# Will this change to a Trainium2 kernel pass its check?

The kernel runs 3 model parts in a row (gpt2xl, stablelm, starcoder3) on the 8 cores of one Trainium2 chip. It is written with Tile and Bass and kept as a source tree under src/, which a build step joins into one file. The check builds it, runs it in the instruction-level simulator with the race detector on, and compares the outputs with a reference. The source before the change passes.

## The change

~~~diff
--- a/src/common/consts.py
+++ b/src/common/consts.py
@@ -12,6 +12,10 @@
     g.affine_select(m.mask_kq, m.mask_kq, [[1, 128]], ALU.is_ge, NEVER, base=0, channel_multiplier=-1)
     g.memset(m.ones, 1.0)
     g.memset(m.minus_half, -0.5)
+    g.memset(m.V[:, :, :, 64:65], 1.0)
+    for t in m.KTr:
+        m.nc.scalar.copy(t[64:65, :, :].rearrange("p s t -> p (s t)").rearrange("p (n e) -> p n e", e=128),
+                         m.ones[64:65, :].unsqueeze(1).to_broadcast([1, 12, 128]))
 def rows(queue, stage, vector, at, n):
     full = n // 128
     queue.dma_start(stage[at:at + full, :], vector[0:full * 128].rearrange("(r c) -> r c", c=128))
--- a/src/common/lines.py
+++ b/src/common/lines.py
@@ -13,6 +13,10 @@
                 continue
             self.seen[mark[0].name] = mark[1]
             self.e.wait_ge(mark[0].sem, mark[1])
+    def mark(self):
+        return self, self.n, self.part
+    def settle(self):
+        self.wait(self.mark())
 class Section:
     def __init__(self, m, serial):
         self.m, self.ends, self.serial = m, {}, serial
--- a/src/gpt2xl/front.py
+++ b/src/gpt2xl/front.py
@@ -6,31 +6,32 @@
 def run(m):
     with section(m, "front") as s:
         x = [loads.x(m, s, b) for b in range(3)]
-        w = {n: loads.heads(m, s, dst, "w_" + n) for n, dst in (("v", m.wv), ("q", m.wq), ("k", m.wk))}
-        m.nc.vector.memset(m.KTr[0][64:65, :, :], 1.0)
-        m.nc.vector.memset(m.KTr[1][64:65, :, :], 1.0)
-        m.nc.vector.memset(m.V[:, :, :, 64:65], 1.0)
-        stage, bv = vectors.second(m, s)
-        centred, turned, x_free, xhat_free, used = {}, {}, {}, {}, 0
+        m.pid = m.nc.sync.partition_id()
+        w = {"V": loads.heads(m, s, m.wv, "w_v")}
+        stage, bv = vectors.of_heads(m, s)
+        w["Q"] = loads.heads(m, s, m.wq, "w_q")
+        centred, turned, x_free, xhat_free, used, cols = {}, {}, {}, {}, 0, None
         for step in ORDER:
             b = int(step[1])
             if step[0] == "C":
                 if b > 2:
                     x.append(loads.x(m, s, b, *x_free[b - 3]))
                 centred[b], x_free[b] = norm1.centre(m, s, b, x[b], (xhat_free.get(b - 2),))
+                if b == 0:
+                    w["K"] = loads.heads(m, s, m.wk, "w_k")
                 if b == 5:
+                    vectors.rest(m, s)
                     loads.big(m, s)
                 continue
             if step[0] == "T":
                 turned[b], xhat_free[b] = norm1.turn(m, s, b, centred[b])
                 continue
             bank, used = m.bank[4 + used % 4], used + 1
-            if step == "V0":
-                cols = consts.turned(m, s, m.stage1b, m.cols1, 26, 37, m.bank[7], stage)
             if step[0] == "V":
-                qkv.values(m, s, b, bank, w["v"], bv, *turned[b])
-            else:
-                ready = [mark for i in range(3) for mark in turned[3 * b + i]]
-                wt, dst, bias = (m.wq, m.QT, 52) if step[0] == "Q" else (m.wk, m.KTr, 54)
-                qkv.heads(m, s, wt, dst, bias, b, int(step[2]), bank, w[step[0].lower()], cols, *ready)
+                qkv.values(m, s, b, bank, w["V"], bv, *turned[b])
+                continue
+            cols = cols or consts.turned(m, s, m.stage1b, m.cols1, 26, 4, bank, stage)
+            ready = [mark for i in range(3) for mark in turned[3 * b + i]]
+            wt, dst, bias = (m.wq, m.QT, 26) if step[0] == "Q" else (m.wk, m.KTr, 28)
+            qkv.heads(m, s, wt, dst, bias, b, int(step[2]), bank, w[step[0]], cols, *ready)
 
--- a/src/gpt2xl/norm2.py
+++ b/src/gpt2xl/norm2.py
@@ -14,14 +14,15 @@
     pad = [m.pool.tick(m.nc.gpsimd.memset(t[64:128, 12, :], 0.0)) for t in m.h2own]
     s.last(m.pool, *m.h2own)
     tiles = [(128 * k, c.krows(k)) for k in range(c.KT)]
-    gains, biases = columns(m, 26, 39)
+    gains, biases = columns(m, 30, 43)
     for h, (lo, hi) in enumerate(c.HALVES):
         ps = flip.transposes(m, s, m.xhat2[lo:hi, :], tiles, banks[2 * h:2 * h + 2], 9, *ready)
         dst = lambda k, t=m.h2own[h]: t[0:c.krows(k), k, :]
         flip.scaled(m, s, ps, dst, gains, biases, *pad)
     return ready
 def with_bias(m, s, loaded, ready):
-    m.pool.wait(*loaded, *ready, (m.pool, m.pool.n, m.pool.part))
+    m.pool.settle()
+    m.pool.wait(*loaded, *ready)
     mark = m.pool.tick(m.nc.gpsimd.tensor_tensor(m.xres, m.xres, m.rowd, ALU.add))
     s.last(m.pool, m.xres, m.rowd)
     return mark
--- a/src/gpt2xl/plan.py
+++ b/src/gpt2xl/plan.py
@@ -29,7 +29,8 @@
     m.rowb = p("rowb", "D", 3200, [112, c.D])
     m.rowd = p("rowd", "G", 10752, [112, c.D])
     m.stage1 = p("stage1", "H", 0, [26, 128])
-    m.stage1b = p("stage1b", "H", 256, [37, 128])
+    m.stage1b = p("stage1b", "H", 256, [4, 128])
+    m.stage1c = p("stage1c", "H", 512, [33, 128])
     m.st = [p(f"st{i}", "K", at, [128, 4, 6], F32) for i, at in enumerate((2304, 2112))]
     m.mv = [p(f"mv{i}", "K", at, [128, 4], F32) for i, at in enumerate((2400, 2208))]
     m.mx = p("mx", "K", 1760, [128, 3, 2], F32)
--- a/src/gpt2xl/project.py
+++ b/src/gpt2xl/project.py
@@ -4,8 +4,10 @@
 ALU = mybir.AluOpType
 def residual(m, s, loaded):
     g = m.nc.gpsimd
+    m.pool.settle()
     m.pool.wait(m.pool.tick(g.memset(m.xres[32:64, :], 0.0)), *loaded)
     for lo, hi in c.HALVES:
+        m.pool.settle()
         mark = m.pool.tick(g.tensor_tensor(m.xres[lo:hi, :], m.xown[lo:hi, :], m.rowb[lo:hi, :], ALU.add))
     s.last(m.pool, m.xres, m.xown, m.rowb)
     return mark
--- a/src/gpt2xl/up.py
+++ b/src/gpt2xl/up.py
@@ -2,13 +2,15 @@
 from src.common import gemm
 from src.gpt2xl import config as c
 ACT = mybir.ActivationFunctionType
-def run(m, s, half, banks):
+def run(m, s, half, banks, after_first=None):
     nc = m.nc
     for f in range(c.FT):
         r, bank = c.frows(f), banks[(c.FT * half + f) % len(banks)]
         ps = bank.f32[0:r, 0:c.HALF]
         pairs = [(m.wup[0:c.krows(k), k, 128 * f:128 * f + r], m.h2T[half][0:c.krows(k), :, k, :]) for k in range(c.KT)]
         read = gemm.chain(m, s, ps, bank, pairs)
+        if after_first and not f:
+            after_first(read)
         m.act.wait(read)
         dst = m.hid[half][0:r, f, :].rearrange("p (b o a) -> p o b a", b=3, o=8)
         mark = m.act.tick(nc.scalar.activation(dst, ps.rearrange("p (o b a) -> p o b a", o=8, b=3), ACT.Gelu_apprx_tanh,
--- a/src/gpt2xl/vectors.py
+++ b/src/gpt2xl/vectors.py
@@ -3,23 +3,30 @@
 from src.gpt2xl import config as c
 def first(m):
     m.nc.vector.memset(m.stage1, 0.0)
+    m.nc.vector.memset(m.stage1c, 0.0)
     for n, name in enumerate(("g_a", "b_a")):
         rows(m.nc.scalar, m.stage1, m.ins["gpt2xl_" + name], 13 * n, c.D)
 def heads(m, name, v):
-    at = 26 + 2 * name
+    at = 2 * name
     own = lambda lo, n: v[bass.ds(m.pid * 192 + lo, n)][None, :]
     return [(m.stage1b[at:at + 1, :], own(0, 128)), (m.stage1b[at + 1:at + 2, 0:64], own(128, 64)), (m.stage1b[at + 1:at + 2, 64:128], v[1536:1600][None, :])]
-def second(m, s):
+def of_heads(m, s):
     i = m.ins
-    mark = m.dve.tick(m.nc.vector.memset(m.stage1b, 0.0))
-    s.last(m.dve, m.stage1b)
-    parts = heads(m, 0, i["gpt2xl_b_q"]) + heads(m, 1, i["gpt2xl_b_k"])
-    parts += row_parts(m.stage1b, i["gpt2xl_g_m"], 0, c.D) + row_parts(m.stage1b, i["gpt2xl_b_m"], 13, c.D)
-    parts += row_parts(m.stage1b, i["gpt2xl_b_up"], 30, c.FF)
-    stage = m.stream.load(s, m.stage1b, parts, mark)
+    stage = m.stream.load(s, m.stage1b, heads(m, 0, i["gpt2xl_b_q"]) + heads(m, 1, i["gpt2xl_b_k"]))
     v = i["gpt2xl_b_v"]
     bv = m.stream.load(s, m.bv, [(m.bv[:, 0:192], v[bass.ds(m.pid * 192, 192)][None, :]), (m.bv[:, 192:256], v[1536:1600][None, :])])
     return stage, bv
+def rest(m, s):
+    i, parts = m.ins, []
+    for name, at, n in (("g_m", 0, c.D), ("b_m", 13, c.D), ("b_up", 26, c.FF)):
+        parts += row_parts(m.stage1c, i["gpt2xl_" + name], at, n)
+    m.stream.load(s, m.stage1c, parts)
+    parts = []
+    for name, at, n in (("stablelm_g_m", 0, 2048), ("stablelm_b_m", 16, 2048), ("starcoder3_g_a", 32, 3072), ("starcoder3_b_a", 56, 3072)):
+        parts += row_parts(m.stage2, i[name], at, n)
+    m.stream.load(s, m.stage2, parts)
+    for dst, name in ((m.cosb, "cos"), (m.sinb, "sin")):
+        m.stream.load(s, dst, [(dst, i["starcoder3_" + name][0:1, :].to_broadcast([72, 64]))])
 def row_parts(stage, v, at, n):
     full = n // 128
     parts = [(stage[at:at + full, :], v[0:full * 128].rearrange("(r c) -> r c", c=128))]
--- a/src/main.py
+++ b/src/main.py
@@ -17,7 +17,7 @@
     }
 def tile_stack_gpt2xl_stablelm_starcoder3_kernel(tc, ins, outs):
     nc = tc.nc
-    m = SimpleNamespace(tc=tc, nc=nc, outs=[o[:, :] for o in outs], arena=Arena(nc), pid=nc.partition_id())
+    m = SimpleNamespace(tc=tc, nc=nc, outs=[o[:, :] for o in outs], arena=Arena(nc), pid=None)
     m.ins = {k: v[tuple(slice(None) for _ in v.shape)] for k, v in ins.items()}
     m.bank = m.arena.bank
     tables.place(m)
--- a/src/schedule.py
+++ b/src/schedule.py
@@ -19,27 +19,27 @@
     for dst, name in names:
         m.stream.load(s, dst, tiled(dst, m.ins[name]), *after)
 def prologue(m):
+    vectors.first(m)
     consts.make(m)
-    vectors.first(m)
+    scratch = m.mixT.rearrange("p k t -> p (k t)")
+    consts.pick(m, scratch[:, 0:128].rearrange("p (r a) -> p r a", r=8))
+    constants3.pick8(m, scratch[0:64, 128:192].rearrange("p (r a) -> p r a", r=8))
+    constants3.make(m)
     consts.columns(m, m.stage1, m.cols1, 26, 0)
-def constants(m):
-    consts.pick(m, m.mixT.rearrange("p k t -> p (k t)")[:, 0:128].rearrange("p (r a) -> p r a", r=8))
-    constants3.pick8(m, m.mixT.rearrange("p k t -> p (k t)")[0:64, 128:192].rearrange("p (r a) -> p r a", r=8))
-    constants3.make(m)
-    for a, name, d in ((0, "stablelm_g_m", 2048), (16, "stablelm_b_m", 2048), (32, "starcoder3_g_a", 3072), (56, "starcoder3_b_a", 3072)):
-        consts.rows(m.nc.scalar, m.stage2, m.ins[name], a, d)
-    consts.columns(m, m.stage2, m.cols2, 80, 1)
 def gpt2xl_attention(m):
     front.run(m)
-    constants(m)
     with section(m, "own") as s:
         rows = loads.owned(m, s)
         keys3.load(m, s, m.Kn, "k_past")
+        weights(m, s, [(m.wg, "stablelm_w_gate"), (m.wu, "stablelm_w_up")])
         for t in (m.mixown, m.mix24):
             m.pool.tick(m.nc.gpsimd.memset(t[32:64, :, :], 0.0))
         s.last(m.pool, m.mixown, m.mix24)
+        m.pool.settle()
+        constants3.signed_sine(m, s)
         project.residual(m, s, rows)
-        weights(m, s, [(m.wg, "stablelm_w_gate"), (m.wu, "stablelm_w_up")])
+        consts.turned(m, s, m.stage1c, m.cols1, 30, 33, m.bank[6])
+        consts.turned(m, s, m.stage2, m.cols2, 0, 80, m.bank[7])
     state = ({}, {}, {})
     attention.run_a(m, state)
     exchanges.scatter_mix(m, 0)
@@ -54,13 +54,10 @@
     exchanges.gather_h2(m)
     with section(m, "keys") as s:
         keys3.turn(m, s, m.bank[2:6])
-    for h in range(2):
-        with section(m, f"up{h}") as s:
-            if h:
-                weights(m, s, [(m.wd2, "stablelm_w_down")])
-            read = up.run(m, s, h, m.bank[0:4])
-            if h:
-                keys3.load(m, s, m.V3, "v_past", read)
+    with section(m, "up0") as s:
+        up.run(m, s, 0, m.bank[0:4], lambda mark: (weights(m, s, [(m.wd2, "stablelm_w_down")], mark), keys3.load(m, s, m.V3, "v_past")))
+    with section(m, "up1") as s:
+        up.run(m, s, 1, m.bank[0:4])
 def block(m, b, banks, before=None):
     with section(m, f"down{b}") as s:
         if before:
@@ -80,24 +77,24 @@
         enter2.turn(m, s, centred[0], m.bank[4])
     enter2.gather(m)
     enter3.gather_residual(m)
+    exchanges.gather_y0(m, 0)
     block(m, 5, m.bank[5:8] + m.bank[0:1])
 def stablelm(m):
     with section(m, "hidden_a") as s:
-        for f in range(2):
-            hidden2.run(m, s, f, m.bank[1 + 2 * f:3 + 2 * f])
-        weights(m, s, [(m.w3[:, :, 0:384], "starcoder3_w_q")])
+        for f in range(4):
+            hidden2.run(m, s, f, m.bank[1 + 2 * (f % 2):3 + 2 * (f % 2)])
+            if not f:
+                after = m.pe.mark()
+                weights(m, s, [(m.w3[:, :, 0:384], "starcoder3_w_q"), (m.w3[:, :, 384:416], "starcoder3_w_k"), (m.w3[:, :, 416:448], "starcoder3_w_v")], after)
+                m.stream.load(s, m.b3, [(m.b3[:, a:a + n], m.ins["starcoder3_" + name][None, :]) for a, name, n in ((0, "b_q", 384), (384, "b_k", 32), (416, "b_v", 32))])
+                m.stream.load(s, m.bo3, [(m.bo3, m.ins["starcoder3_b_o"][None, :])])
     with section(m, "finish_b") as s:
         finish.run(m, s, 1, m.bank[5:8], c1.CHUNKS)
-    exchanges.gather_y0(m, 0)
     exchanges.gather_y0(m, 1)
     with section(m, "hidden_b") as s:
-        weights(m, s, [(m.w3[:, :, 384:416], "starcoder3_w_k"), (m.w3[:, :, 416:448], "starcoder3_w_v")])
-        for f in range(2, c2.FT):
-            read = hidden2.run(m, s, f, m.bank[1 + 2 * (f % 2):3 + 2 * (f % 2)])
+        for f in range(4, c2.FT):
+            hidden2.run(m, s, f, m.bank[1 + 2 * (f % 2):3 + 2 * (f % 2)])
         down2.pad(m, s)
-        weights(m, s, [(m.wo3, "starcoder3_w_o")], read)
-        m.stream.load(s, m.b3, [(m.b3[:, a:a + n], m.ins["starcoder3_" + name][None, :]) for a, name, n in ((0, "b_q", 384), (384, "b_k", 32), (416, "b_v", 32))])
-        m.stream.load(s, m.bo3, [(m.bo3, m.ins["starcoder3_b_o"][None, :])])
     with section(m, "down2_0") as s:
         down2.run(m, s, 0, m.bank[4:8])
     enter3.gather_parts(m)
@@ -107,10 +104,12 @@
 def starcoder3(m):
     with section(m, "enter3") as s:
         mark = enter3.rows(m, s, m.bank[4:8])
+        weights(m, s, [(m.wo3, "starcoder3_w_o")], mark)
         ready = enter3.centre(m, s, mark)
         h3 = enter3.turn(m, s, ready, m.bank[0])
         project3.run(m, s, h3, m.bank[1])
     project3.scatter(m)
+    m.nc.sync.dma_start(m.outs[0], m.y0all, max_dma_last_dim=1600)
     with section(m, "finish2") as s:
         down2.finish(m, s, m.bank[2:6])
     down2.output(m)
@@ -131,6 +130,5 @@
     gpt2xl_middle(m)
     gpt2xl_down(m)
     stablelm(m)
-    m.nc.sync.dma_start(m.outs[0], m.y0all)
     starcoder3(m)
 
--- a/src/stablelm/plan.py
+++ b/src/stablelm/plan.py
@@ -7,9 +7,9 @@
     m.wd2 = p("wd2", "A", 0, [128, c.FT, c.D])
     m.xhatl = p("xhatl", "F", 4096, [32, c.D])
     m.h1own = [p(f"h1own{j}", "F", 8192 + 512 * j, [128, c.KT, 16]) for j in range(2)]
-    m.h1T = p("h1T", "E", 0, [128, 16, 256])
+    m.h1T = p("h1T", "B", 0, [128, 16, 256])
     m.gained = p("gained", "F", 0, [128, 2, 256], F32)
-    m.part2 = [p(f"part2{j}", "E", 8448 + 4096 * j, [128, c.D]) for j in range(2)]
+    m.part2 = [p(f"part2{j}", "B", 8448 + 4096 * j, [128, c.D]) for j in range(2)]
     m.hid2 = p("hid2", "G", 0, [128, c.FT, c.T])
     m.silu = [p(f"silu{i}", "G", 2304 + 768 * i, [128, c.T], F32) for i in range(2)]
     m.recv2 = [p(f"recv2{j}", "F", 9600 + 4096 * j, [128, c.D]) for j in range(2)]
--- a/src/starcoder3/constants.py
+++ b/src/starcoder3/constants.py
@@ -2,12 +2,13 @@
 from src.common.consts import NEVER
 ALU = mybir.AluOpType
 AX = mybir.AxisListType
+def signed_sine(m, s):
+    g = m.nc.gpsimd
+    m.pool.wait(m.pool.tick(g.tensor_scalar(m.ss[:, 0, :], m.sinb, -1.0, None, ALU.mult)))
+    m.pool.tick(g.tensor_copy(m.ss[:, 1, :], m.sinb))
+    s.last(m.pool, m.ss, m.sinb)
 def make(m):
-    nc, i = m.nc, m.ins
-    for dst, name in ((m.cosb, "cos"), (m.sinb, "sin")):
-        nc.scalar.dma_start(dst, i["starcoder3_" + name][0:1, :].to_broadcast([72, 64]))
-    nc.gpsimd.tensor_scalar(m.ss[:, 0, :], m.sinb, -1.0, None, ALU.mult)
-    nc.gpsimd.tensor_copy(m.ss[:, 1, :], m.sinb)
+    nc = m.nc
     nc.gpsimd.memset(m.mask3, 0.0)
     nc.gpsimd.affine_select(m.mask3, m.mask3, [[0, 2], [-1, 3], [0, 12]], ALU.is_equal, NEVER, base=0, channel_multiplier=1)
 def pick8(m, stage):
--- a/src/starcoder3/plan.py
+++ b/src/starcoder3/plan.py
@@ -4,7 +4,7 @@
     p = m.arena.place
     m.KT3 = p("KT3", "A", 24576, [128, c.PAIRS, c.NJ, 128])
     m.Kn = p("Kn", "E", 0, [128, c.PAIRS, c.NJ, 128])
-    m.V3 = p("V3", "B", 0, [128, c.PAIRS, c.NJ, 128])
+    m.V3 = p("V3", "E", 0, [128, c.PAIRS, c.NJ, 128])
     m.y0odd = p("y0odd", "B", 16896, [64, 1600])
     m.w3 = p("w3", "B", 20800, [128, c.KT, 448])
     m.wo3 = p("wo3", "C", 0, [128, c.KT, 384])
@@ -16,22 +16,22 @@
     m.x3own = p("x3own", "D", 1024, [24, 384])
     m.mixc = p("mixc", "D", 18432, [128, 24, 24])
     m.h3T = p("h3T", "G", 8192, [128, c.KT, 24])
-    m.q3 = p("q3", "E", 0, [24, 448], F32)
-    m.q72 = p("q72", "E", 1792, [72, 128], F32)
-    m.kn = p("kn", "E", 2304, [3, 256], F32)
-    m.vn = p("vn", "E", 3328, [3, 256], F32)
-    m.vnb = p("vnb", "E", 4352, [3, 256])
-    m.turn = [p(f"turn{i}", "E", 4864 + 512 * i, [72, 128], F32) for i in range(2)]
+    m.q3 = p("q3", "B", 0, [24, 448], F32)
+    m.q72 = p("q72", "B", 1792, [72, 128], F32)
+    m.kn = p("kn", "B", 2304, [3, 256], F32)
+    m.vn = p("vn", "B", 3328, [3, 256], F32)
+    m.vnb = p("vnb", "B", 4352, [3, 256])
+    m.turn = [p(f"turn{i}", "B", 4864 + 512 * i, [72, 128], F32) for i in range(2)]
     m.turn += [p(f"turn{i}", "D", i * 1024, [3, 256], F32) for i in (2, 3)]
-    m.qr = p("qr", "E", 5888, [72, 128])
-    m.kr = p("kr", "E", 6144, [3, 256])
-    m.qT3 = p("qT3", "E", 6656, [128, 72])
-    m.kT3 = p("kT3", "E", 6816, [128, 2, 3])
-    m.mx3 = [p(f"mx3{i}", "E", 6848 + 160 * i, [128, 72]) for i in range(3)]
-    m.snb = p("snb", "E", 7328, [3, 72])
-    m.diag = p("diag", "E", 7488, [72, 72])
-    m.neg72 = p("neg72", "E", 7648, [72, 1], F32)
-    m.bo3 = p("bo3", "E", 7680, [1, 384])
+    m.qr = p("qr", "B", 5888, [72, 128])
+    m.kr = p("kr", "B", 6144, [3, 256])
+    m.qT3 = p("qT3", "B", 6656, [128, 72])
+    m.kT3 = p("kT3", "B", 6816, [128, 2, 3])
+    m.mx3 = [p(f"mx3{i}", "B", 6848 + 160 * i, [128, 72]) for i in range(3)]
+    m.snb = p("snb", "B", 7328, [3, 72])
+    m.diag = p("diag", "B", 7488, [72, 72])
+    m.neg72 = p("neg72", "B", 7648, [72, 1], F32)
+    m.bo3 = p("bo3", "B", 7680, [1, 384])
     m.P3 = p("P3", "G", 0, [128, c.NJ, c.NS])
     m.pnew = p("pnew", "G", 1600, [3, 72])
     m.mixT3 = p("mixT3", "G", 1792, [128, 72])
~~~

## Review

The diff moves h1T, part2, V3, q3 and other tiles between regions "E" and "B" and adds stage1c at "H" offset 512. Start from the name m.arena.place in the hunks of the plan files: where are the regions defined, how large are they, and how are overlapping tiles told apart from live ones?

~~~text
$ grep -rnE 'class Arena|def place|arena|p\(f?"[A-Za-z0-9{}]+", "[BEHK]"' src
src/main.py:4:from src.common.arena import Arena
src/main.py:20:    m = SimpleNamespace(tc=tc, nc=nc, outs=[o[:, :] for o in outs], arena=Arena(nc), pid=nc.partition_id())
src/main.py:22:    m.bank = m.arena.bank
src/starcoder3/plan.py:1:from src.common.arena import F32
src/starcoder3/plan.py:3:def place(m):
src/starcoder3/plan.py:4:    p = m.arena.place
src/starcoder3/plan.py:6:    m.Kn = p("Kn", "E", 0, [128, c.PAIRS, c.NJ, 128])
src/starcoder3/plan.py:7:    m.V3 = p("V3", "B", 0, [128, c.PAIRS, c.NJ, 128])
src/starcoder3/plan.py:8:    m.y0odd = p("y0odd", "B", 16896, [64, 1600])
src/starcoder3/plan.py:9:    m.w3 = p("w3", "B", 20800, [128, c.KT, 448])
src/starcoder3/plan.py:19:    m.q3 = p("q3", "E", 0, [24, 448], F32)
src/starcoder3/plan.py:20:    m.q72 = p("q72", "E", 1792, [72, 128], F32)
src/starcoder3/plan.py:21:    m.kn = p("kn", "E", 2304, [3, 256], F32)
src/starcoder3/plan.py:22:    m.vn = p("vn", "E", 3328, [3, 256], F32)
src/starcoder3/plan.py:23:    m.vnb = p("vnb", "E", 4352, [3, 256])
src/starcoder3/plan.py:24:    m.turn = [p(f"turn{i}", "E", 4864 + 512 * i, [72, 128], F32) for i in range(2)]
src/starcoder3/plan.py:26:    m.qr = p("qr", "E", 5888, [72, 128])
src/starcoder3/plan.py:27:    m.kr = p("kr", "E", 6144, [3, 256])
src/starcoder3/plan.py:28:    m.qT3 = p("qT3", "E", 6656, [128, 72])
src/starcoder3/plan.py:29:    m.kT3 = p("kT3", "E", 6816, [128, 2, 3])
src/starcoder3/plan.py:30:    m.mx3 = [p(f"mx3{i}", "E", 6848 + 160 * i, [128, 72]) for i in range(3)]
src/starcoder3/plan.py:31:    m.snb = p("snb", "E", 7328, [3, 72])
src/starcoder3/plan.py:32:    m.diag = p("diag", "E", 7488, [72, 72])
src/starcoder3/plan.py:33:    m.neg72 = p("neg72", "E", 7648, [72, 1], F32)
src/starcoder3/plan.py:34:    m.bo3 = p("bo3", "E", 7680, [1, 384])
src/starcoder3/plan.py:42:    m.mv3 = p("mv3", "K", 2272, [24, 4], F32)
src/starcoder3/plan.py:43:    m.cosb = p("cosb", "K", 3040, [72, 64])
src/starcoder3/plan.py:44:    m.sinb = p("sinb", "K", 3168, [72, 64])
src/starcoder3/plan.py:45:    m.ss = p("ss", "K", 3296, [72, 2, 64], F32)
src/starcoder3/plan.py:46:    m.st3 = p("st3", "K", 1952, [24, 6, 6], F32)
src/starcoder3/plan.py:47:    m.pick8 = p("pick8", "K", 3808, [64, 24])
src/starcoder3/plan.py:48:    m.mask3 = p("mask3", "K", 3872, [3, 2, 3, 12])
src/common/arena.py:21:class Arena:
src/common/arena.py:28:    def place(self, name, zone, at, shape, dtype=BF16):
src/common/lines.py:22:            self.ends.setdefault(name, [self.m.arena.whole[name], {}])[1][line.name] = (line, line.n)
src/common/tables.py:1:from src.common.arena import BF16, F32
src/common/tables.py:2:def place(m):
src/common/tables.py:3:    p = m.arena.place
src/common/tables.py:4:    m.ident = p("ident", "K", 0, [128, 128])
src/common/tables.py:7:    m.ones = p("ones", "K", 768, [128, 128])
(69 lines in all)
~~~

The grep answered in part: class Arena starts at src/common/arena.py line 21 and its place at line 28, and src/common/lines.py line 22 stores m.arena.whole[name] in ends under the tensor's name; the gpt2xl and stablelm placements were cut off. The next lines are to show the zones and their sizes.

~~~text
$ cat -n src/common/arena.py | sed -n '1,50p'
1	from concourse import mybir
2	BF16, F32 = mybir.dt.bfloat16, mybir.dt.float32
3	P = 128
4	SLAB = 212_800
5	ZONE = dict(
6	    A=0,
7	    B=41_600,
8	    C=84_800,
9	    D=129_856,
10	    E=149_824,
11	    F=166_720,
12	    G=186_688,
13	    H=202_112,
14	    K=208_512,
15	)
16	class Bank:
17	    def __init__(self, nc, n):
18	        self.f32 = nc.alloc_psum_tensor(f"bank{n}", [P, 512], F32)[:]
19	        self.bf16 = self.f32.bitcast(BF16)
20	        self.freed = ()
21	class Arena:
22	    def __init__(self, nc):
23	        self.nc = nc
24	        self.base = (nc.sbuf_base + 31) // 32 * 32
25	        self.slab = nc.alloc_sbuf_tensor("slab", [P, SLAB], mybir.dt.uint8)
26	        self.bank = [Bank(nc, n) for n in range(8)]
27	        self.whole = {b.f32.tensor.name: b.f32 for b in self.bank}
28	    def place(self, name, zone, at, shape, dtype=BF16):
29	        size = 4 if dtype == F32 else 2
30	        for n in shape[1:]:
31	            size *= n
32	        start = ZONE[zone] + at
33	        assert start % 32 == 0 and start + size <= SLAB, (name, start, size)
34	        t = self.nc.alloc_sbuf_tensor_at(name, list(shape), dtype, offset=self.base + start)[:]
35	        self.whole[t.tensor.name] = t
36	        return t
~~~

The lines show fixed zones, B at 41600 and E at 149824, H at 202112 to K at 208512, and no check against overlap. Hazards now: tiles moved to B or E meeting live bytes; waits lost across sections; pool settles. Next, from line 22 of src/common/lines.py: how do section and line record ends and make a later section wait?

~~~text
$ cat -n src/common/lines.py | sed -n '1,80p'
1	from contextlib import contextmanager
2	class Line:
3	    def __init__(self, m, name, engine, step=1):
4	        self.name, self.e, self.sem, self.step = name, engine, m.tc.alloc_semaphore("line_" + name), step
5	        self.n, self.seen, self.part = 0, {}, None
6	    def tick(self, inst):
7	        inst.then_inc(self.sem, self.step)
8	        self.n += self.step
9	        return self, self.n, self.part
10	    def wait(self, *marks):
11	        for mark in marks:
12	            if mark is None or mark[2] != self.part or self.seen.get(mark[0].name, 0) >= mark[1]:
13	                continue
14	            self.seen[mark[0].name] = mark[1]
15	            self.e.wait_ge(mark[0].sem, mark[1])
16	class Section:
17	    def __init__(self, m, serial):
18	        self.m, self.ends, self.serial = m, {}, serial
19	    def last(self, line, *tensors):
20	        for t in tensors:
21	            name = t.tensor.name
22	            self.ends.setdefault(name, [self.m.arena.whole[name], {}])[1][line.name] = (line, line.n)
23	    def fill(self, done):
24	        for t, by in self.ends.values():
25	            for line, n in by.values():
26	                done.setdefault((line.sem, n), []).append(t)
27	        for line in self.m.lines:
28	            if line.n:
29	                done.setdefault((line.sem, line.n), [])
30	@contextmanager
31	def section(m, name):
32	    done, s = {}, Section(m, m.sections)
33	    m.sections += 1
34	    for line in m.lines:
35	        line.n, line.seen, line.part = 0, {}, s.serial
36	    with m.tc.tile_critical(name=name, done=done):
37	        yield s
38	        s.fill(done)
39	def make(m):
40	    nc = m.nc
41	    m.sections = 0
42	    m.pe, m.act, m.dve, m.pool, m.sp = (
43	        Line(m, n, e) for n, e in (("pe", nc.tensor), ("act", nc.scalar), ("dve", nc.vector), ("pool", nc.gpsimd), ("sp", nc.sync)))
44	    m.lines = [m.pe, m.act, m.dve, m.pool, m.sp]
~~~

A section is a tile_critical; Line.wait makes an engine wait for a mark, and marks of another section are skipped through part. fill puts the tensors of ends into the lists of done. Next, the gpt2xl plan around the hunk that adds stage1c: who else lies in H at 512 to 767, and in B?

~~~text
$ cat -n src/gpt2xl/plan.py | sed -n '1,60p'
1	from src.common.arena import F32
2	from src.gpt2xl import config as c
3	def place(m):
4	    p = m.arena.place
5	    m.hT = [p(f"hT{h}", "D", h * 9984, [128, c.KT, c.HALF]) for h in range(2)]
6	    m.h2T = [p(f"h2T{h}", "D", h * 9984, [128, 8, c.KT, 48]) for h in range(2)]
7	    m.recv = [p(f"recv{b}", "D", b * 3200, [128, c.D]) for b in range(c.BLOCKS)]
8	    m.wq, m.wk, m.wv = (p(f"w{n}", "E", 6656 * i, [128, c.KT, 256]) for i, n in enumerate("qkv"))
9	    m.xt = [p(f"xt{i}", "F", 3072 + 3200 * i, [128, c.D]) for i in range(3)]
10	    m.xhat = [p(f"xhat{i}", "F", 12672 + 3200 * i, [128, c.D]) for i in range(2)]
11	    m.PT = [p(f"PT{i}", "F", 7680 + 4608 * i, [128, 6, c.HALF]) for i in range(2)]
12	    m.mix = [p(f"mix{h}", "F", 16896 + 1536 * h, [128, 3, 256]) for h in range(2)]
13	    m.mixown = p("mixown", "F", 0, [112, 8, 192])
14	    m.mix24 = p("mix24", "F", 3072, [112, 8, 64])
15	    m.mixT = p("mixT", "F", 4096, [128, c.KT, 112])
16	    m.xhat2 = p("xhat2", "F", 7680, [112, c.D])
17	    m.h2own = [p(f"h2own{h}", "F", 10880 + 1248 * h, [128, c.KT, 48]) for h in range(2)]
18	    m.part = [p(f"part{b}", "F", 3200 * b, [128, c.D]) for b in range(c.BLOCKS)]
19	    m.QT = [p(f"QT{h}", "G", 3072 * h, [65, c.SLOTS, c.HALF]) for h in range(2)]
20	    m.KTr = [p(f"KTr{h}", "G", 6144 + 3072 * h, [65, c.SLOTS, c.HALF]) for h in range(2)]
21	    m.V = p("V", "G", 12288, [128, c.BLOCKS, c.SLOTS, 65])
22	    m.hid = [p(f"hid{h}", "G", 5376 * h, [128, c.FT, c.HALF]) for h in range(2)]
23	    m.y0 = p("y0own", "G", 10752, [112, c.D])
24	    m.xres = p("xres", "H", 0, [112, c.D], F32)
25	    m.wo = p("wo", "A", 0, [128, c.KT, c.D])
26	    m.wup = p("wup", "B", 0, [128, c.KT, c.FF])
27	    m.wdn = p("wdn", "B", 20800, [128, c.FT, c.D])
28	    m.xown = p("xown", "D", 0, [112, c.D])
29	    m.rowb = p("rowb", "D", 3200, [112, c.D])
30	    m.rowd = p("rowd", "G", 10752, [112, c.D])
31	    m.stage1 = p("stage1", "H", 0, [26, 128])
32	    m.stage1b = p("stage1b", "H", 256, [37, 128])
33	    m.st = [p(f"st{i}", "K", at, [128, 4, 6], F32) for i, at in enumerate((2304, 2112))]
34	    m.mv = [p(f"mv{i}", "K", at, [128, 4], F32) for i, at in enumerate((2400, 2208))]
35	    m.mx = p("mx", "K", 1760, [128, 3, 2], F32)
36	    m.negm = p("negm", "K", 2432, [128, c.SLOTS, c.BLOCKS])
37	    m.rinv = [p(f"rinv{i}", "K", at, [128, 3], F32) for i, at in enumerate((2496, 2240))]
38	    m.bv = p("bv", "K", 2528, [1, 256])
~~~

H holds xres at 0, 112 rows of 1600 F32 values, so bytes 0 to 6399 cover stage1c at 512 to 767; B holds wup at 0 and wdn at 20800. Hazard first in weight: the diff puts turned on stage1c after project.residual writes xres in section own. Next, src/common/consts.py: which engine reads stage, and on what waits?

~~~text
$ cat -n src/common/consts.py | sed -n '1,50p'
1	from concourse import mybir
2	from src.common.arena import BF16, F32
3	ALU = mybir.AluOpType
4	NEVER = -1e30
5	def make(m):
6	    g = m.nc.gpsimd
7	    g.memset(m.ident, 1.0)
8	    g.affine_select(m.ident, m.ident, [[-1, 128]], ALU.is_equal, 0.0, base=0, channel_multiplier=1)
9	    g.memset(m.mask_qk, 0.0)
10	    g.affine_select(m.mask_qk, m.mask_qk, [[-1, 128]], ALU.is_ge, NEVER, base=0, channel_multiplier=1)
11	    g.memset(m.mask_kq, 0.0)
12	    g.affine_select(m.mask_kq, m.mask_kq, [[1, 128]], ALU.is_ge, NEVER, base=0, channel_multiplier=-1)
13	    g.memset(m.ones, 1.0)
14	    g.memset(m.minus_half, -0.5)
15	def rows(queue, stage, vector, at, n):
16	    full = n // 128
17	    queue.dma_start(stage[at:at + full, :], vector[0:full * 128].rearrange("(r c) -> r c", c=128))
18	    if n % 128:
19	        queue.dma_start(stage[at + full:at + full + 1, 0:n % 128], vector[full * 128:n][None, :])
20	def columns(m, stage, cols, n, bank):
21	    nc = m.nc
22	    nc.tensor.transpose(m.bank[bank].bf16[:, 0:n], stage[0:n, :], m.ident[0:n, 0:n])
23	    nc.vector.tensor_copy(cols[:, 0:n], m.bank[bank].bf16[:, 0:n])
24	def turned(m, s, stage, cols, at, n, bank, *ready):
25	    ps = bank.bf16[:, 0:n]
26	    m.pe.wait(*ready, *bank.freed)
27	    m.dve.wait(m.pe.tick(m.nc.tensor.transpose(ps, stage[0:n, :], m.ident[0:n, 0:n])))
28	    mark = m.dve.tick(m.nc.vector.tensor_copy(cols[:, at:at + n], ps))
29	    bank.freed = (mark,)
30	    s.last(m.pe, stage, m.ident, bank.f32)
31	    s.last(m.dve, cols, bank.f32)
32	    return mark
33	def pick(m, stage):
34	    nc = m.nc
35	    nc.gpsimd.memset(stage, 1.0)
36	    nc.gpsimd.affine_select(stage, stage, [[-16, 8], [-1, 16]], ALU.is_equal, 0.0, base=0, channel_multiplier=1)
37	    nc.vector.memset(m.pick, 0.0)
38	    nc.vector.tensor_reduce(m.pick[:, 32:48], stage.rearrange("p r a -> p a r"), mybir.AxisListType.X, ALU.max)
~~~

turned waits in pe only for ready marks and bank.freed; the two calls in section own pass no ready, so lines 24-32 hold nothing between the transpose of stage1c on PE and a pool write of xres. Open: could tile_critical itself order or refuse accesses to overlapping tensors within one section? This grep looks for its definition.

~~~text
$ grep -rnE 'tile_critical|class .*Critical|def .*(critical|overlap)|[Rr]ace.?[Dd]etect' lib/concourse
(library or docs, not printed)
~~~

The grep pointed to lib/concourse/tile_rust.pyi lines 847-849 for tile_critical, and lines 823-829 only to calls that order nothing in such a body. Read there: does the section wait for earlier users of each tensor at entry, and does anything order instructions on different engines within the body?

~~~text
$ cat -n lib/concourse/tile_rust.pyi | sed -n '845,912p'
(library or docs, not printed)
~~~

Those stub lines did not show whether the body orders engines or what it waits for; they show just the signature with done. Question, from tile_critical in src/common/lines.py line 36: do the docs state that instructions of one body get no ordering from Tile, and how its entry waits are placed?

~~~text
$ grep -rnE tile_critical docs
(library or docs, not printed)
~~~

The grep answered by line 118 of docs/trainium-docs/programming-models/02-tile.md: among the instructions of one body Tile inserts no waits. Open still: when does each engine enter a section with done, so that PE could read stage1c before or after the pool write of xres? These lines are to show the entry rule and the release by done.

~~~text
$ cat -n docs/trainium-docs/programming-models/02-tile.md | sed -n '114,172p'
(library or docs, not printed)
~~~

Lines 118, 153 and 169 answered: with done=, Tile holds a body instruction back until prior work on the tensors that the instruction uses is through, but how the body's own instructions are ordered among themselves is left to the kernel. The overlap of stage1c and xres stays open; so does m.pid, set in the diff by nc.sync alone. Who uses m.pid, who writes xres, and where do stage2 and the loads behind rows stand?

~~~text
$ grep -rnE 'm\.pid|partition_id|m\.xres|stage2|class Stream|def (load|owned|residual|x|heads|big)\(|m\.stream =|project\.residual' src
src/main.py:20:    m = SimpleNamespace(tc=tc, nc=nc, outs=[o[:, :] for o in outs], arena=Arena(nc), pid=nc.partition_id())
src/main.py:29:        m.stream = Stream(m)
src/starcoder3/enter.py:36:    m.stream.load(s, m.x3own, [(m.x3own, m.x3[:, bass.ds(m.pid * 384, 384)])], whole, reads=(m.x3,))
src/starcoder3/keys.py:3:def load(m, s, dst, name, *after):
src/schedule.py:30:        consts.rows(m.nc.scalar, m.stage2, m.ins[name], a, d)
src/schedule.py:31:    consts.columns(m, m.stage2, m.cols2, 80, 1)
src/schedule.py:41:        project.residual(m, s, rows)
src/common/stream.py:3:class Stream:
src/common/stream.py:8:    def load(self, s, dst, parts, *after, reads=()):
src/common/tables.py:12:    m.stage2 = p("stage2", "K", 4032, [80, 128])
src/build.py:158:def load(name):
src/gpt2xl/norm2.py:11:    ready = [norm.centred(m, s, line, m.xhat2[:, a:b], m.xres[:, a:b], mv, mark)
src/gpt2xl/norm2.py:25:    mark = m.pool.tick(m.nc.gpsimd.tensor_tensor(m.xres, m.xres, m.rowd, ALU.add))
src/gpt2xl/norm2.py:26:    s.last(m.pool, m.xres, m.rowd)
src/gpt2xl/project.py:5:def residual(m, s, loaded):
src/gpt2xl/project.py:7:    m.pool.wait(m.pool.tick(g.memset(m.xres[32:64, :], 0.0)), *loaded)
src/gpt2xl/project.py:9:        mark = m.pool.tick(g.tensor_tensor(m.xres[lo:hi, :], m.xown[lo:hi, :], m.rowb[lo:hi, :], ALU.add))
src/gpt2xl/project.py:10:    s.last(m.pool, m.xres, m.xown, m.rowb)
src/gpt2xl/project.py:30:        mark = m.dve.tick(nc.vector.tensor_tensor(m.xres[:, a:a + size], ps, m.xres[:, a:a + size], ALU.add))
src/gpt2xl/project.py:34:        mark = m.dve.tick(nc.vector.bn_stats(m.st[0][0:112, n, :], m.xres[:, a:a + size]))
src/gpt2xl/project.py:35:    s.last(m.dve, m.xres, m.st[0])
src/gpt2xl/plan.py:24:    m.xres = p("xres", "H", 0, [112, c.D], F32)
src/gpt2xl/vectors.py:8:def heads(m, name, v):
src/gpt2xl/vectors.py:10:    own = lambda lo, n: v[bass.ds(m.pid * 192 + lo, n)][None, :]
src/gpt2xl/vectors.py:21:    bv = m.stream.load(s, m.bv, [(m.bv[:, 0:192], v[bass.ds(m.pid * 192, 192)][None, :]), (m.bv[:, 192:256], v[1536:1600][None, :])])
src/gpt2xl/finish.py:12:        mark = m.dve.tick(m.nc.vector.tensor_tensor(m.y0[lo:hi, a:a + size], ps, m.xres[lo:hi, a:a + size], ALU.add))
src/gpt2xl/finish.py:14:        s.last(m.dve, bank.f32, m.xres, m.y0)
src/gpt2xl/loads.py:4:def x(m, s, b, *after):
src/gpt2xl/loads.py:6:def heads(m, s, dst, name):
src/gpt2xl/loads.py:8:    return m.stream.load(s, dst, tiled(dst[:, :, 0:192], w[:, bass.ds(m.pid * 192, 192)]) + tiled(dst[:, :, 192:256], w[:, 1536:1600]))
src/gpt2xl/loads.py:9:def big(m, s):
src/gpt2xl/loads.py:12:def owned(m, s):
src/gpt2xl/loads.py:16:        parts.append((m.xown[lo:lo + 16, :], m.ins["gpt2xl_x"][bass.ds(m.pid * 16 + 128 * b, 16), :]))
src/gpt2xl/qkv.py:5:def heads(m, s, w, dst, bias, half, mt, bank, *ready):
~~~

Answered: xres is H 0, written by the pool memset and adds of residual, by DVE at project.py line 30 and by pool at norm2.py line 25; stage2 is K 4032; the users of m.pid that load tiles go through m.stream.load. Next, src/common/stream.py from its class line 3: which engine queues those loads, and can a wait in it reach PE?

~~~text
$ cat -n src/common/stream.py | sed -n '1,40p'
1	from src.common.lines import Line
2	RING = 8
3	class Stream:
4	    def __init__(self, m):
5	        self.m, self.n = m, 0
6	        self.slots = [Line(m, f"load{i}", None, step=16) for i in range(RING)]
7	        m.lines += self.slots
8	    def load(self, s, dst, parts, *after, reads=()):
9	        slot = self.slots[self.n % RING]
10	        self.n += 1
11	        if slot.n:
12	            self.m.sp.wait((slot, slot.n, slot.part))
13	        self.m.sp.wait(*after)
14	        for to, src in parts:
15	            mark = slot.tick(self.m.nc.sync.dma_start(to, src))
16	        s.last(slot, dst, *reads)
17	        return mark
18	def tiled(dst, src):
19	    n, rest = divmod(src.shape[0], 128)
20	    parts = [(dst[:, 0:n, :], src[0:n * 128, :].rearrange("(k p) n -> p k n", p=128))]
21	    return parts + ([(dst[0:rest, n, :], src[n * 128:, :])] if rest else [])
~~~

From the grep, src/gpt2xl/loads.py line 12 defines owned, whose marks are the rows that project.residual takes as loaded: are these marks of loads alone, or could one of them stand behind a PE mark of section own?

~~~text
$ cat -n src/gpt2xl/loads.py | sed -n '1,30p'
1	from concourse import bass
2	from src.common.stream import tiled
3	from src.gpt2xl import config as c
4	def x(m, s, b, *after):
5	    return m.stream.load(s, m.xt[b % 3], [(m.xt[b % 3], m.ins["gpt2xl_x"][128 * b:128 * b + 128, :])], *after)
6	def heads(m, s, dst, name):
7	    w = m.ins["gpt2xl_" + name]
8	    return m.stream.load(s, dst, tiled(dst[:, :, 0:192], w[:, bass.ds(m.pid * 192, 192)]) + tiled(dst[:, :, 192:256], w[:, 1536:1600]))
9	def big(m, s):
10	    for dst, name in ((m.wo, "w_o"), (m.wup, "w_up"), (m.wdn, "w_down")):
11	        m.stream.load(s, dst, tiled(dst, m.ins["gpt2xl_" + name]))
12	def owned(m, s):
13	    parts = []
14	    for b in range(c.BLOCKS):
15	        lo = 16 * (b % 3) + 64 * (b // 3)
16	        parts.append((m.xown[lo:lo + 16, :], m.ins["gpt2xl_x"][bass.ds(m.pid * 16 + 128 * b, 16), :]))
17	    return m.stream.load(s, m.xown, parts), m.stream.load(s, m.rowb, [(m.rowb, m.ins["gpt2xl_b_o"][None, :].partition_broadcast(112))])
18	def bias_down(m, s):
19	    return m.stream.load(s, m.rowd, [(m.rowd, m.ins["gpt2xl_b_down"][None, :].partition_broadcast(112))])
~~~

Answered: a load runs on sync and waits in sp for its slot and its after marks; owned passes no after mark, so its two marks name loads alone, never PE. The count of a slot is waited for before reuse within a section. Hence no printed line orders the transpose of stage1c against the pool writes of xres. Does the check report this pair?

## Verdict

1. The change loads stage1c in section front and transposes it in section own, after project.residual in source order. 2. Placement: stage1c is H 512, 33 rows of 128 BF16, so bytes 512-767 of partitions 0-32. xres is H 0, 112 rows of 1600 F32 (plan.py line 24), covering them. arena.py line 28 does not reject overlap. 3. Before, stage1b was transposed in front and xres first written in own, so Tile ordered the aliases at the section edge. 4. Now both accesses lie in one body. With done=, Tile orders these two aliases, placed under different names, at its edges, and adds no wait from one of its instructions to another. 5. consts.turned lines 24-32 makes PE wait for ready (none here) and bank.freed (marks of another section are skipped by Line.wait). Residual's pool waits name pool ticks and the loads of owned; stream.py and owned name no PE mark. 6. The memset of xres rows 32-63 hits partition 32, the last row of stage1c. PE read and pool write are unordered either way: this risk weighs most and should fire as a data race. 7. Closed: stage2 is K 4032, 256 bytes a row, apart from H; settle waits for pool's own ticks. 8. Open, weighed lower: the moves of h1T, part2 and q3 from E to B, against wup, wdn and w3, and of V3 from B to E; the y0all output on sync; starcoder3/enter.py line 36 with m.pid. Their users were not all read.

Forecast: data race.

## The check

~~~text
tile_stack_gpt2xl_stablelm_starcoder3.py: 41 modules, 1319 lines
E   concourse.bass_interp.WorkerRaceCondition: Worker process crashed during simulation: 1 (exit code 1), 2 (exit code 1), 3 (exit code 1), 4 (exit code 1), 5 (exit code 1), 6 (exit code 1), 7 (exit code 1), 8 (exit code 1)
E   Worker 1 raised bass_rust.RaceCondition: Single-core race (core 0)
E   WRITE(timed_kernel/xres_145) without proper synchronization with prior op READ(timed_kernel/stage1c_154) which is PE instruction #270, but this WRITE is only synchronized with PE instructions through #269.
E   Prior Instruction I-958 :  PE Matmult wait:S[line_pe]>=27 out=[dt.bfloat16@bank6_set:[[1024, 128], [1, 33]]] in=[dt.bfloat16@timed_kernel/ident_94_set:[[128, 33], [1, 33]], dt.bfloat16@timed_kernel/stage1c_154_set:[[128, 33], [1, 128]]] start_tensor_calc=True stop_tensor_calc=True is_transpose=True tile_size=(64, 128) tile_position=(0, 0)  update:S[line_pe]++1 layer=timed_kernel
E   Current Instruction I-951 :  PL Memset wait:S[PE_88]>=1 out=[dt.float32@timed_kernel/xres_145_set+51200:[[1600, 32], [1, 1600]]] mode=Const constant=0  update:S[line_pool]++1 layer=timed_kernel
E   Prior READ AP: PhysicalAccessPattern(ap=[[128, 33], [1, 128]], offset=0, dtype=dt.bfloat16, dynamic_ap_info=None, memref='timed_kernel/stage1c_154', memsetref='timed_kernel/stage1c_154_set', shape_register=None, bass_ap=None)
E   Current WRITE AP: PhysicalAccessPattern(ap=[[1600, 32], [1, 1600]], offset=51200, dtype=dt.float32, dynamic_ap_info=None, memref='timed_kernel/xres_145', memsetref='timed_kernel/xres_145_set', shape_register=None, bass_ap=None)
E   Shadow view of prior READ:399
E   Shadow view of current WRITE:533
E   Prior Instruction Traceback:
E     File "test_sim_stack_gpt2xl_stablelm_starcoder3.py", line 1161, in test_tile_stack_gpt2xl_stablelm_starcoder3
E       _rtest()
E     File "test_sim_stack_gpt2xl_stablelm_starcoder3.py", line 867, in test_tile_stack_gpt2xl_stablelm_starcoder3
E       _ret = tile_stack_gpt2xl_stablelm_starcoder3_kernel(tc, ins, outs)
E     File "src/main.py:30, in tile_stack_gpt2xl_stablelm_starcoder3_kernel
E       schedule__run(m)
E     File "src/schedule.py:129, in schedule__run
E       schedule__gpt2xl_attention(m)
E     File "src/schedule.py:41, in schedule__gpt2xl_attention
E       common_consts__turned(m, s, m.stage1c, m.cols1, 30, 33, m.bank[6])
E     File "src/common/consts.py:31, in common_consts__turned
E       m.dve.wait(m.pe.tick(m.nc.tensor.transpose(ps, stage[0:n, :], m.ident[0:n, 0:n])))
E   Current Instruction Traceback:
E     File "test_sim_stack_gpt2xl_stablelm_starcoder3.py", line 1161, in test_tile_stack_gpt2xl_stablelm_starcoder3
E       _rtest()
E     File "test_sim_stack_gpt2xl_stablelm_starcoder3.py", line 867, in test_tile_stack_gpt2xl_stablelm_starcoder3
E       _ret = tile_stack_gpt2xl_stablelm_starcoder3_kernel(tc, ins, outs)
E     File "src/main.py:30, in tile_stack_gpt2xl_stablelm_starcoder3_kernel
E       schedule__run(m)
E     File "src/schedule.py:129, in schedule__run
E       schedule__gpt2xl_attention(m)
E     File "src/schedule.py:40, in schedule__gpt2xl_attention
E       gpt2xl_project__residual(m, s, rows)
E     File "src/gpt2xl/project.py:8, in gpt2xl_project__residual
E       m.pool.wait(m.pool.tick(g.memset(m.xres[32:64, :], 0.0)), *loaded)
E   caused by RuntimeError: in instruction I-951: OpDebugInfo(OpDebugInfoData { op_name: None, tensorizer_id: None, filename: Some("tile_stack_gpt2xl_stablelm_starcoder3.py"), lineno: Some(613), bass_funcname: Some("gpt2xl_project__residual"), kernel_name: Some("test_tile_stack_gpt2xl_stablelm_starcoder3:timed_kernel"), 
E   (The other workers' errors are in this exception's `raised`, and on stderr.)
1 failed
~~~

## Finding the cause

The check reports this pair: the pool memset of xres at src/gpt2xl/project.py line 8 against the PE transpose of stage1c at src/schedule.py line 41. Before a wait is added, section own must be seen in the changed file: does a body line there let PE or DVE wait for pool, so that a pool wait on turned's mark closes a cycle?

~~~text
$ cat -n src/schedule.py | sed -n '10,62p'
10	from src.starcoder3 import constants as constants3
11	from src.starcoder3 import enter as enter3
12	from src.starcoder3 import keys as keys3
13	from src.starcoder3 import output as output3
14	from src.starcoder3 import project as project3
15	from src.starcoder3 import rotary as rotary3
16	from src.starcoder3 import scores as scores3
17	from src.starcoder3 import values as values3
18	def weights(m, s, names, *after):
19	    for dst, name in names:
20	        m.stream.load(s, dst, tiled(dst, m.ins[name]), *after)
21	def prologue(m):
22	    vectors.first(m)
23	    consts.make(m)
24	    scratch = m.mixT.rearrange("p k t -> p (k t)")
25	    consts.pick(m, scratch[:, 0:128].rearrange("p (r a) -> p r a", r=8))
26	    constants3.pick8(m, scratch[0:64, 128:192].rearrange("p (r a) -> p r a", r=8))
27	    constants3.make(m)
28	    consts.columns(m, m.stage1, m.cols1, 26, 0)
29	def gpt2xl_attention(m):
30	    front.run(m)
31	    with section(m, "own") as s:
32	        rows = loads.owned(m, s)
33	        keys3.load(m, s, m.Kn, "k_past")
34	        weights(m, s, [(m.wg, "stablelm_w_gate"), (m.wu, "stablelm_w_up")])
35	        for t in (m.mixown, m.mix24):
36	            m.pool.tick(m.nc.gpsimd.memset(t[32:64, :, :], 0.0))
37	        s.last(m.pool, m.mixown, m.mix24)
38	        m.pool.settle()
39	        constants3.signed_sine(m, s)
40	        project.residual(m, s, rows)
41	        consts.turned(m, s, m.stage1c, m.cols1, 30, 33, m.bank[6])
42	        consts.turned(m, s, m.stage2, m.cols2, 0, 80, m.bank[7])
43	    state = ({}, {}, {})
44	    attention.run_a(m, state)
45	    exchanges.scatter_mix(m, 0)
46	    attention.run_b(m, state)
47	    exchanges.scatter_mix(m, 1)
48	def gpt2xl_middle(m):
49	    with section(m, "project") as s:
50	        rowd = loads.bias_down(m, s)
51	        mark = project.multiply(m, s, project.turned(m, s, m.bank[0:2]), m.bank[2:6])
52	        ready = norm2.run(m, s, mark, m.bank[6:8] + m.bank[0:2])
53	        norm2.with_bias(m, s, (rowd,), ready)
54	    exchanges.gather_h2(m)
55	    with section(m, "keys") as s:
56	        keys3.turn(m, s, m.bank[2:6])
57	    with section(m, "up0") as s:
58	        up.run(m, s, 0, m.bank[0:4], lambda mark: (weights(m, s, [(m.wd2, "stablelm_w_down")], mark), keys3.load(m, s, m.V3, "v_past")))
59	    with section(m, "up1") as s:
60	        up.run(m, s, 1, m.bank[0:4])
61	def block(m, b, banks, before=None):
62	    with section(m, f"down{b}") as s:
~~~

Lines 31-42 answered: in the body of own as printed no PE or DVE wait names pool; the pool waits are settle, signed_sine and the residual. So a pool wait on the mark that turned returns closes no cycle there. The patch orders the write of xres behind that mark.

The detector names the pool memset of xres rows 32-63 (src/gpt2xl/project.py line 8) as unordered with the PE transpose that reads stage1c (src/schedule.py line 41, src/common/consts.py turned). stage1c is H 512, bytes 512-767 of 33 partitions; xres is H 0, 6400 bytes a partition, so they share partition 32 in this memset. Both stand in the body of section own, where Tile adds no wait between instructions; pool is synchronized with PE through #269, the transpose is #270. The change set it off by placing turned of stage1c in own, after project.residual, with no pool wait on its mark. The mark that turned returns is the DVE copy, which waits for the transpose, so a pool wait on it before residual covers the PE read and orders all of residual's writes.

~~~diff
--- a/src/schedule.py
+++ b/src/schedule.py
@@ -37,8 +37,8 @@
         s.last(m.pool, m.mixown, m.mix24)
         m.pool.settle()
         constants3.signed_sine(m, s)
+        m.pool.wait(consts.turned(m, s, m.stage1c, m.cols1, 30, 33, m.bank[6]))
         project.residual(m, s, rows)
-        consts.turned(m, s, m.stage1c, m.cols1, 30, 33, m.bank[6])
         consts.turned(m, s, m.stage2, m.cols2, 0, 80, m.bank[7])
     state = ({}, {}, {})
     attention.run_a(m, state)
~~~

The check likely passes: PE reads stage1c, DVE copies to cols1, and pool then writes xres, so the reported pair is ordered. A cycle is unlikely, since the printed body of own has no PE or DVE wait on pool. The region moves from E to B were not read through and remain the main doubt.

~~~text
tile_stack_gpt2xl_stablelm_starcoder3.py: 41 modules, 1319 lines
Relative error of output 0 in the simulator: 3.959e-03
Relative error of output 1 in the simulator: 5.571e-03
Relative error of output 2 in the simulator: 6.178e-03
1 passed
~~~

The fix was run again with one part left out at a time (lines of the changed kernel):
- src/schedule.py:40: needed; without it: E   concourse.bass_interp.WorkerFailure: Worker process crashed during simulation: 1 (exit code 1), 2 (exit code 1), 3 (exit code 1), 4 (exit code 1), 5 (exit code 1), 6 (exit code 1), 7 (exit code 1)
- src/schedule.py:41: needed; without it: E   concourse.bass_interp.WorkerRaceCondition: Worker process crashed during simulation: 1 (exit code 1), 2 (exit code 1), 3 (exit code 1), 4 (exit code 1), 5 (exit code 1), 6 (exit code 1), 7 (exit c

## Why

In src/gpt2xl/plan.py stage1c (H 512) shares bytes with xres (H 0). In section own, PE transposed stage1c in consts.turned and pool's memset in project.residual wrote xres, with no wait between them. docs/trainium-docs/programming-models/02-tile.md leaves such order inside a tile_critical body to the kernel. The first run raised RaceCondition: the memset was synchronized with PE only through #269, and the transpose was #270. The patch put turned before residual and made pool wait for its mark; the check passed. No run isolates that wait: leaving out line 40 dropped the transpose too.

In these runs, a PE transpose of a stage tile and pool's write of xres over its bytes failed in one section without a wait between them, and held in separate sections (stage1b) or with pool waiting for turned's mark.

Read before the verdict: src/common/arena.py:1-50, src/common/lines.py:1-80, src/gpt2xl/plan.py:1-60, src/common/consts.py:1-50, lib/concourse/tile_rust.pyi:845-912, docs/trainium-docs/programming-models/02-tile.md:114-172, src/common/stream.py:1-40, src/gpt2xl/loads.py:1-30.
